# Will this change to a Trainium2 kernel pass its check?

The kernel runs 3 model parts in a row (beit, dsv2, gptneo) on the 8 cores of one Trainium2 chip. It is written with Tile and Bass and kept as a source tree under src/, which a build step joins into one file. The check builds it, runs it in the instruction-level simulator with the race detector on, and compares the outputs with a reference. The source before the change passes.

## The change

~~~diff
--- a/src/beit/attention.py
+++ b/src/beit/attention.py
@@ -1,32 +1,34 @@
 from concourse import mybir
+from src.beit.qkv import values
 from src.common.consts import first_column
 from src.common.order import NUMBER
 from src.common.sems import RING
 from src.common.softmax import attend
 ACT = mybir.ActivationFunctionType
-def run(nc, arena, c, t, s, at, values):
+SCORES = (0, 1, 2, 6)
+def run(nc, arena, c, t, s, at):
     bv = first_column("beit_b_v")
+    own = (slice(0, 64), slice(64, 128))
     for n in (NUMBER["beit.hank0"], NUMBER["beit.hank1"]):
         nc.tensor.wait_ge(s.ring[n % RING], 16 * (n // RING + 1))
-    def scores(n):
-        h, i = n // 4, n % 4
-        own, q = slice(h * 64, h * 64 + 64), slice(i * 128, (i + 1) * 128)
-        lo = 384 - 128 * i
-        nc.tensor.matmul(arena.bank(n % 3), c.flip[:], t.hank[:, h, lo:lo + 512], start=True, stop=False)
-        nc.tensor.matmul(arena.bank(n % 3), t.qT[own, q], t.kT[own, :], start=False, stop=True).then_inc(s.pe, 1)
-    def mix(h):
-        own = slice(h * 64, h * 64 + 64)
+    def scores(tiles):
+        for n in tiles:
+            lo = 384 - 128 * (n // 2)
+            nc.tensor.matmul(arena.bank(SCORES[n % 4]), c.flip[:], t.hank[:, n % 2, lo:lo + 512], start=True, stop=False)
+        for n in tiles:
+            q = slice(n // 2 * 128, n // 2 * 128 + 128)
+            nc.tensor.matmul(arena.bank(SCORES[n % 4]), t.qT[own[n % 2], q], t.kT[own[n % 2], :], start=False, stop=True).then_inc(s.pe, 1)
+    def mix(_):
         for r in range(4):
-            mm = nc.tensor.matmul(arena.banks[4 + h][own, :], t.v[:, r, own], t.pt[:, h, r, :], start=r == 0, stop=r == 3)
+            for h in range(2):
+                mm = nc.tensor.matmul(arena.banks[4][own[h], :], t.v[:, r, own[h]], t.pt[:, h, r, :], start=r == 0, stop=r == 3)
         mm.then_inc(s.pe, 1)
-    def leave(h):
-        own = slice(h * 64, h * 64 + 64)
-        nc.scalar.activation(t.mixT[own, :], arena.banks[4 + h][own, :], ACT.Identity,
-                             bias=c.cols_a[own, bv:bv + 1], scale=1.0).then_inc(s.act, 1)
-    nc.tensor.wait_ge(s.dve, at[2])
+    def leave(_):
+        nc.scalar.activation(t.mixT[:], arena.bank(4), ACT.Identity, bias=c.cols_a[:, bv:bv + 1], scale=1.0).then_inc(s.act, 1)
+    nc.tensor.wait_ge(s.dve, at[2] - 1)
     nc.tensor.wait_ge(s.act, at[1])
-    at, left = attend(nc, arena, c, s, at, [512] * 8, scores, t.p, t.small[:, 8:40], (3, 7),
-                      lambda n: t.pt[:, n // 4, :, n % 4 * 128:n % 4 * 128 + 128], (0, 1, 2, 4, 5, 6), {0: (5, (2, 3)), 1: (8, (6, 7))}, mix, leave, 6,
-                      lambda at: values(nc, arena, t, s, at))
+    at, left = attend(nc, arena, c, s, at, [512] * 8, SCORES, 2, scores, t.p, t.small[:, 8:40], (3, 7),
+                      lambda n: t.pt[:, n % 2, :, n // 2 * 128:n // 2 * 128 + 128], (0, 1, 2, 4, 5, 6), {0: (8, (6, 7))}, mix, leave,
+                      None, lambda n, pe, act: values(nc, arena, t, s, n, pe, act))
     return at
 
--- a/src/beit/qkv.py
+++ b/src/beit/qkv.py
@@ -21,23 +21,28 @@
                 mm.then_inc(s.pe, 1)
     for n, group in enumerate("ab"):
         turn_columns(nc, arena, c, s, group, 7 - n)
-        nc.vector.wait_ge(s.pe, pe + 3 + n)
-        keep_columns(nc, arena, c, s, group, 7 - n)
+    nc.vector.wait_ge(s.pe, pe + 3)
+    keep_columns(nc, arena, c, s, "a", 7)
     nc.vector.wait_ge(s.dve, dve + 1)
     nc.vector.tensor_scalar(t.qT[:], arena.bank(4), c.cols_a[:, bq:bq + 1], config.SCALE, ALU.add, ALU.mult).then_inc(s.dve, 1)
+    nc.vector.wait_ge(s.pe, pe + 4)
+    keep_columns(nc, arena, c, s, "b", 6)
     nc.scalar.wait_ge(s.dve, dve + 1)
     nc.scalar.activation(t.kT[:], arena.bank(5), ACT.Identity, bias=c.cols_a[:, bk:bk + 1], scale=1.0).then_inc(s.act, 1)
     return pe + 4, act + 1, dve + 3, pool
-def values(nc, arena, t, s, at):
-    pe, act, dve, pool = at
-    load = NUMBER["beit.wv"]
-    nc.tensor.wait_ge(s.ring[load % RING], 16 * (load // RING + 1))
-    for r in range(4):
-        for k in range(8):
-            mm = nc.tensor.matmul(arena.bank(7)[:, r * 128:(r + 1) * 128], t.hT[:, k, r * 128:(r + 1) * 128], t.wv[:, k, :],
-                                  start=k == 0, stop=k == 7)
+def values(nc, arena, t, s, r, pe, act):
+    if r == 0:
+        load = NUMBER["beit.wv"]
+        nc.tensor.wait_ge(s.ring[load % RING], 16 * (load // RING + 1))
+    if r > 3:
+        return pe, act
+    for k in range(8):
+        mm = nc.tensor.matmul(arena.bank(5)[:, r * 128:(r + 1) * 128], t.hT[:, k, r * 128:(r + 1) * 128], t.wv[:, k, :],
+                              start=k == 0, stop=k == 7)
+    if r < 3:
+        return pe, act
     mm.then_inc(s.pe, 1)
     nc.scalar.wait_ge(s.pe, pe + 1)
-    nc.scalar.copy(t.v[:, :, :], arena.bank(7).rearrange("p (r e) -> p r e", r=4)).then_inc(s.act, 1)
-    return pe + 1, act + 1, dve, pool
+    nc.scalar.copy(t.v[:, :, :], arena.bank(5).rearrange("p (r e) -> p r e", r=4)).then_inc(s.act, 1)
+    return pe + 1, act + 1
 
--- a/src/beit/stages.py
+++ b/src/beit/stages.py
@@ -36,9 +36,9 @@
         consts.load_first(nc, c, s, k.ins)
         consts.load_columns(nc, c, s, k.ins)
         at = norm_in.run(nc, arena, c, t, s)
-        done.update({(s.dve, at[2] + 1): [c.cols_a[:]], (s.dve, at[2] + 2): [c.cols_b[:]]})
+        done.update({(s.dve, at[2] + 1): [c.cols_a[:]], (s.dve, at[2] + 3): [c.cols_b[:]]})
         at = qkv.run(nc, arena, c, t, s, at)
-        at = mix.run(nc, arena, c, t, s, at, qkv.values)
+        at = mix.run(nc, arena, c, t, s, at)
         settle(done, s, at, [t.x, t.h, t.hT, t.stats, t.aggr, t.small, t.wq, t.wk, t.wv, t.qT, t.kT, t.v, t.p, t.pt, t.mixT, t.hank,
                              t.gb, c.eye, c.flip, c.ones, c.first, c.rows_a, c.rows_b, c.eps6, *arena.banks])
 def gains(k):
--- a/src/common/order.py
+++ b/src/common/order.py
@@ -4,9 +4,9 @@
     "dsv2.wkvr2", "dsv2.wkvr3", "dsv2.lift",
     "dsv2.wo",
     "dsv2.wg0",
-    "dsv2.wu0",
+    "dsv2.wu0", "dsv2.wg1",
     "gptneo.k0", "gptneo.k1",
-    "dsv2.wg1", "dsv2.wu1", "dsv2.sg1", "dsv2.su1", "dsv2.wd0", "dsv2.wd1", "dsv2.wd2", "dsv2.wd3",
+    "dsv2.wu1", "dsv2.sg1", "dsv2.su1", "dsv2.wd0", "dsv2.wd1", "dsv2.wd2", "dsv2.wd3",
     "gptneo.wq", "gptneo.wk", "gptneo.wv", "gptneo.v0", "gptneo.v1", "gptneo.bo", "gptneo.wo",
 )
 NUMBER = {name: n for n, name in enumerate(ORDER)}
--- a/src/common/softmax.py
+++ b/src/common/softmax.py
@@ -3,17 +3,21 @@
 ALU = mybir.AluOpType
 ACT = mybir.ActivationFunctionType
 AX = mybir.AxisListType
-def attend(nc, arena, c, s, at, widths, scores, p, m, turned, dst, on_act, after, mix, leave, idle=None, between=None):
+def attend(nc, arena, c, s, at, widths, ring, group, scores, p, m, turned, dst, on_act, after, mix, leave, idle=None, fill=None):
     pe, act, dve, pool = at
-    count = len(widths)
+    count, ahead = len(widths), len(ring) // group
     of_scores, of_exp, evac, left, due = {}, {}, {}, {}, []
-    for n in range(3):
-        scores(n)
-        pe += 1
-        of_scores[n] = pe
+    def form(g):
+        tiles = range(g * group, min((g + 1) * group, count))
+        scores(tiles)
+        for i, n in enumerate(tiles):
+            of_scores[n] = pe + i + 1
+        return len(tiles)
+    for g in range(ahead):
+        pe += form(g)
     for n in range(-1, count + 1):
         if n + 1 < count:
-            sb, pn, k = arena.bank((n + 1) % 3, widths[n + 1]), p[:, (n + 1) % 3, 0:widths[n + 1]], 4 * n + 4
+            sb, pn, k = arena.bank(ring[(n + 1) % len(ring)], widths[n + 1]), p[:, (n + 1) % 3, 0:widths[n + 1]], 4 * n + 4
             nc.vector.wait_ge(s.pe, of_scores[n + 1])
             nc.vector.tensor_reduce(m[:, k:k + 1], sb, AX.X, ALU.max, negate=True).then_inc(s.dve, 1)
             dve += 1
@@ -21,9 +25,6 @@
             nc.scalar.activation(pn, sb, ACT.Exp, bias=m[:, k:k + 1], scale=1.0, accum_out=m[:, k + 1:k + 2]).then_inc(s.act, 1)
             act += 1
             of_exp[n + 1] = act
-        if n == -1 and between:
-            pe, act, dve, pool = between((pe, act, dve, pool))
-            of_values = act
         if 0 <= n < count:
             pn, k, w = p[:, n % 3, 0:widths[n]], 4 * n, widths[n]
             nc.vector.wait_ge(s.act, of_exp[n])
@@ -34,18 +35,16 @@
             nc.tensor.wait_ge(s.dve, dve)
             if n >= 2:
                 nc.tensor.wait_ge(*evac[n - 2])
-            elif between:
-                nc.tensor.wait_ge(s.act, of_values)
             tp = arena.bank16(turned[n % 2])
             for r in range(w // 128):
                 turn = nc.tensor.transpose(tp[:, r * 128:(r + 1) * 128], pn[:, r * 128:(r + 1) * 128], c.eye[:])
             turn.then_inc(s.pe, 1)
             pe += 1
             of_turn = pe
-            if n + 3 < count:
-                scores(n + 3)
-                pe += 1
-                of_scores[n + 3] = pe
+            if (n + 1) % group == 0 and n + 1 + (ahead - 1) * group < count:
+                pe += form((n + 1) // group + ahead - 1)
+            if fill is not None:
+                pe, act = fill(n, pe, act)
             if idle is not None:
                 warm(nc, arena, c, idle, 1)
         for h, ready in due:
--- a/src/dsv2/attention.py
+++ b/src/dsv2/attention.py
@@ -8,7 +8,8 @@
         nc.vector.tensor_scalar(t.residg[:, m, :].rearrange("p (r c) -> p r c", r=6), t.resid[:, 2:8, m, :],
                                 c.cols_b[:, g + m:g + m + 1], None, ALU.mult)
 def run(nc, arena, c, t, s, at):
-    def scores(n):
+    def scores(tiles):
+        n = tiles[0]
         h, i = n // 3, n % 3
         q, out = slice(i * 128, (i + 1) * 128), arena.bank(n % 3, 128 * (i + 1))
         nc.tensor.matmul(out, t.qn[:, h, q], t.kn[:, h, 0:128 * (i + 1)], start=True, stop=False)
@@ -25,7 +26,7 @@
     nc.tensor.wait_ge(s.act, at[1])
     nc.tensor.wait_ge(s.dve, at[2])
     (pe, act, dve, pool), left = attend(
-        nc, arena, c, s, at, [128, 256, 384] * 2, scores, t.p, t.small[:, 4:28], (4, 7),
+        nc, arena, c, s, at, [128, 256, 384] * 2, (0, 1, 2), 1, scores, t.p, t.small[:, 4:28], (4, 7),
         lambda n: t.pt[:, n // 3, 0:n % 3 + 1, n % 3 * 128:n % 3 * 128 + 128], (1, 4), {0: (3, (1, 2)), 1: (6, (4, 5))}, mix, leave)
     return (pe, act, dve, pool), left[0]
 
--- a/src/dsv2/stages.py
+++ b/src/dsv2/stages.py
@@ -15,6 +15,8 @@
         scatter(cc, 2, beit.flat(t.resid), b.y0T[:].rearrange("p d (s k) c -> p (d s) (k c)", k=2))
         done = {}
         with tc.tile_critical(name="dsv2_entry", done=done):
+            nc.sync.wait_ge(s.pe, 2)
+            k.load(done, "dsv2.wu0", "dsv2.wg1")
             warm(nc, arena, c, 6, 4)
             at = latents.norm(nc, arena, c, t, s)
             at = latents.turn(nc, arena, c, t, s, at)
@@ -24,11 +26,8 @@
             settle(done, s, at, [t.wqc, t.latn, t.ktmp, t.krot, t.kcs, t.small, t.hT0, t.hT1, t.qn, t.qr, t.qtab,
                                  c.eye, c.ones, c.cols_b, c.eps6, *arena.banks])
         gather(cc, 3, beit.flat(t.lat), t.lsrc[:].rearrange("p k c -> p (k c)"))
-        beit.rows(k)
         done = {}
         with tc.tile_critical(name="dsv2_mix", done=done):
-            nc.sync.wait_ge(s.pe, 1)
-            k.load(done, "dsv2.wu0", "dsv2.wu0")
             warm(nc, arena, c, 0, 10)
             at = lift.run(nc, arena, c, t, s)
             at, first = mix.run(nc, arena, c, t, s, at)
@@ -37,6 +36,7 @@
                                  c.eye, c.ones, c.mask, c.cols_b, *arena.banks])
         for h, (dst, src) in enumerate(((t.mix0, t.mixs0), (t.mix1, t.mixs1))):
             gather(cc, 4 + h, dst[:], src[:])
+        beit.rows(k)
 def experts(k):
     nc, tc, arena, c, s, t = k.nc, k.tc, k.arena, k.c, k.s, k.d
     with tc.collective(replica_groups=EVERY, shared_outs=[x[:] for x in (t.xg0, t.xg1, t.ssall, t.x2all)], sems=4) as cc:
@@ -58,7 +58,7 @@
     done = {}
     with tc.tile_critical(name="dsv2_up", done=done):
         nc.sync.wait_ge(s.pe, 1)
-        k.load(done, "dsv2.wg1", "gptneo.wo")
+        k.load(done, "dsv2.wu1", "gptneo.wo")
         warm(nc, arena, c, 7, 3)
         at = hidden.up(nc, arena, c, t, s)
         settle(done, s, at, [t.xg0, t.xg1, t.wg, t.wu, t.ssall, t.rst, t.rstg, t.gates, t.t1, t.t2, t.sil, t.hid, c.ones, c.eye, c.ones32,
~~~

## Review

The diff splits the two keep_columns steps in src/beit/qkv.py around the qT write and moves the recorded count of c.cols_b in src/beit/stages.py from 2 to 3. Where are keep_columns, turn_columns, cols_a, cols_b, rows_a and rows_b defined and used, so that each wait on these copies can be checked?

~~~text
$ grep -rnE 'keep_columns|turn_columns|cols_a|cols_b|rows_a|rows_b|beit\.rows|def rows' src
src/gptneo/stages.py:21:        settle(done, s, at, [t.xT, t.sums, t.cen, t.sq, k.c.ones32, k.c.cols_b, k.arena.banks[5]])
src/gptneo/stages.py:30:        settle(done, s, at, [t.sums, t.cen, t.hT, k.c.ones32, k.c.cols_b, k.c.eps5, k.arena.banks[6]])
src/gptneo/stages.py:58:def rows_out(k):
src/gptneo/norm.py:21:    return c.cols_b[:, at:at + 16].unsqueeze(2).broadcast_to([128, 16, 16])
src/common/consts.py:13:    "const.rows_a": ("const", 2048, [P, P], BF16),
src/common/consts.py:14:    "const.rows_b": ("const", 2304, [P, P], BF16),
src/common/consts.py:15:    "const.cols_a": ("const", 2560, [P, 64], F32),
src/common/consts.py:16:    "const.cols_b": ("const", 2816, [P, 64], F32),
src/common/consts.py:49:    for group, rows, sem in (("a", c.rows_a, s.cols_a), ("b", c.rows_b, s.cols_b)):
src/common/consts.py:57:def turn_columns(nc, arena, c, s, group, bank):
src/common/consts.py:59:    rows, sem = (c.rows_a, s.cols_a) if group == "a" else (c.rows_b, s.cols_b)
src/common/consts.py:62:def keep_columns(nc, arena, c, s, group, bank):
src/common/consts.py:64:    cols = c.cols_a if group == "a" else c.cols_b
src/common/sems.py:7:        self.cols_a, self.cols_b = tc.alloc_semaphore("cols_a"), tc.alloc_semaphore("cols_b")
src/beit/stages.py:30:        settle(done, s, at, [t.xres, t.bob, t.lsa, t.xown, t.bls, c.cols_a])
src/beit/stages.py:39:        done.update({(s.dve, at[2] + 1): [c.cols_a[:]], (s.dve, at[2] + 2): [c.cols_b[:]]})
src/beit/stages.py:43:                             t.gb, c.eye, c.flip, c.ones, c.first, c.rows_a, c.rows_b, c.eps6, *arena.banks])
src/beit/stages.py:48:        settle(done, k.s, at, [k.d.diag, k.c.eye, k.c.cols_b])
src/beit/stages.py:68:                                 c.cols_a, c.eps6, *[arena.banks[i] for i in (0, 2, 3, 4, 5, 7)]])
src/beit/stages.py:82:            settle(done, s, at, [t.wdn, t.hid, c.cols_a, c.ones, c.eye, *arena.banks])
src/beit/stages.py:93:                                 c.eye, c.ones, c.cols_a, c.cols_b, c.eps6, *arena.banks])
src/beit/stages.py:94:def rows(k):
src/beit/mlp.py:22:        nc.scalar.activation(t.hid[:, m, :], arena.bank(UP[m]), ACT.Gelu_apprx_tanh, bias=c.cols_a[:, b + m:b + m + 1],
src/beit/finish.py:15:        last = nc.vector.scalar_tensor_tensor(t.y0T[:, 0, k, :], y[:, (k % 2) * 64:(k % 2 + 1) * 64], c.cols_a[:, ls + k:ls + k + 1],
src/beit/finish.py:22:        gains = c.cols_b[:, g + 8 * half + 2 * p:g + 8 * half + 2 * p + 2].unsqueeze(2).broadcast_to([128, 2, 64])
src/beit/attention.py:25:                             bias=c.cols_a[own, bv:bv + 1], scale=1.0).then_inc(s.act, 1)
src/beit/out_proj.py:12:    nc.vector.tensor_tensor(t.bls[:], c.cols_a[:, bd:bd + 8], c.cols_a[:, ls:ls + 8], ALU.mult)
src/beit/out_proj.py:62:            gain, bias = c.cols_a[:, g + j:g + j + 1], c.cols_a[:, b + j:b + j + 1]
src/beit/qkv.py:4:from src.common.consts import first_column, keep_columns, turn_columns
src/beit/qkv.py:23:        turn_columns(nc, arena, c, s, group, 7 - n)
src/beit/qkv.py:25:        keep_columns(nc, arena, c, s, group, 7 - n)
src/beit/qkv.py:27:    nc.vector.tensor_scalar(t.qT[:], arena.bank(4), c.cols_a[:, bq:bq + 1], config.SCALE, ALU.add, ALU.mult).then_inc(s.dve, 1)
src/beit/qkv.py:29:    nc.scalar.activation(t.kT[:], arena.bank(5), ACT.Identity, bias=c.cols_a[:, bk:bk + 1], scale=1.0).then_inc(s.act, 1)
src/dsv2/stages.py:25:                                 c.eye, c.ones, c.cols_b, c.eps6, *arena.banks])
src/dsv2/stages.py:27:        beit.rows(k)
src/dsv2/stages.py:37:                                 c.eye, c.ones, c.mask, c.cols_b, *arena.banks])
src/dsv2/stages.py:50:            settle(done, s, at, [t.wo, t.mix0, t.mix1, t.resid, t.residg, t.x2T, t.sq, t.ssrow, c.ones, c.eye, c.cols_b,
src/dsv2/latents.py:51:                            c.cols_b[:, g:g + 4].unsqueeze(2).broadcast_to([128, 4, 64]), ALU.mult)
src/dsv2/attention.py:9:                                c.cols_b[:, g + m:g + m + 1], None, ALU.mult)
src/dsv2/weights.py:10:        d = nc.gpsimd.tensor_scalar(t.diag[:, k, :], c.eye[:], c.cols_b[:, g + k:g + k + 1], None, ALU.mult)
(41 lines in all)
~~~

The result showed the two functions defined at src/common/consts.py lines 57 and 62, called in src/beit/qkv.py with bank 7 minus n, and beit.rows called in src/dsv2/stages.py line 27. In the change tile 3 of the scores uses bank 6, and the tensor wait drops to at[2] - 1. Which engine, bank columns and increment does each of the two functions use, and what are the group tables?

~~~text
$ cat -n src/common/consts.py | sed -n '1,72p'
1	from concourse import mybir
2	from src.common.arena import BF16, F32, P
3	ALU = mybir.AluOpType
4	MASKED = -(2.0 ** 100)
5	TABLE = {
6	    "const.eye": ("const", 0, [P, P], BF16),
7	    "const.flip": ("const", 256, [P, P], BF16),
8	    "const.ones": ("const", 512, [P, P], BF16),
9	    "const.mask": ("const", 768, [P, P], BF16),
10	    "const.eye32": ("const", 1024, [P, P], F32),
11	    "const.ones32": ("const", 1536, [P, P], F32),
12	    "const.halves": ("const", 10240, [P, P], F32),
13	    "const.rows_a": ("const", 2048, [P, P], BF16),
14	    "const.rows_b": ("const", 2304, [P, P], BF16),
15	    "const.cols_a": ("const", 2560, [P, 64], F32),
16	    "const.cols_b": ("const", 2816, [P, 64], F32),
17	    "const.first": ("const", 3136, [P, 2, 8], BF16),
18	    "const.eps6": ("const", 3072, [P, 1], F32),
19	    "const.eps5": ("const", 3104, [P, 1], F32),
20	}
21	COLUMNS = {
22	    "a": [("beit_b_q", 1), ("beit_b_k", 1), ("beit_b_v", 1), ("beit_g_m", 8),
23	          ("beit_b_m", 8), ("beit_b_up", 4), ("beit_b_down", 8), ("beit_ls_m", 8)],
24	    "b": [("dsv2_g_a", 16), ("dsv2_g_c", 4), ("dsv2_g_m", 2), ("gptneo_g_a", 16), ("gptneo_b_a", 16)],
25	}
26	def first_column(name):
27	    for group in COLUMNS.values():
28	        at = 0
29	        for key, n in group:
30	            if key == name:
31	                return at
32	            at += n
33	    raise KeyError(name)
34	def build(nc, c):
35	    g = nc.gpsimd
36	    g.memset(c.ones[:], 1.0)
37	    g.memset(c.ones32[:], 1.0)
38	    g.affine_select(c.eye[:], c.ones[:], [[-1, P]], ALU.is_equal, 0.0, base=0, channel_multiplier=1)
39	    g.affine_select(c.flip[:], c.ones[:], [[1, P]], ALU.is_equal, 0.0, base=1 - P, channel_multiplier=1)
40	    g.affine_select(c.eye32[:], c.ones32[:], [[-1, P]], ALU.is_equal, 0.0, base=0, channel_multiplier=1)
41	    g.memset(c.halves[:], 0.0)
42	    for at in (-64, 0, 64):
43	        g.affine_select(c.halves[:], c.halves[:], [[-1, P]], ALU.not_equal, 0.5, base=at, channel_multiplier=1)
44	    g.memset(c.eps6[:], 1e-6)
45	    g.memset(c.eps5[:], 1e-5)
46	    g.memset(c.mask[:], 0.0)
47	    g.affine_select(c.mask[:], c.mask[:], [[-1, P]], ALU.is_ge, MASKED, base=0, channel_multiplier=1)
48	def load_columns(nc, c, s, ins):
49	    for group, rows, sem in (("a", c.rows_a, s.cols_a), ("b", c.rows_b, s.cols_b)):
50	        at = 0
51	        for key, n in COLUMNS[group]:
52	            nc.scalar.dma_start(rows[at:at + n, :], ins[key][:].rearrange("(k p) -> k p", p=P)).then_inc(sem, 16)
53	            at += n
54	def load_first(nc, c, s, ins):
55	    for n, key in enumerate(("beit_g_a", "beit_b_a")):
56	        nc.scalar.dma_start(c.first[:, n, :], ins[key][:].rearrange("(p k) -> p k", k=8)).then_inc(s.first, 16)
57	def turn_columns(nc, arena, c, s, group, bank):
58	    n = sum(n for _, n in COLUMNS[group])
59	    rows, sem = (c.rows_a, s.cols_a) if group == "a" else (c.rows_b, s.cols_b)
60	    nc.tensor.wait_ge(sem, 16 * len(COLUMNS[group]))
61	    nc.tensor.transpose(arena.bank16(bank)[:, 0:n], rows[0:n, :], c.eye[0:n, 0:n]).then_inc(s.pe, 1)
62	def keep_columns(nc, arena, c, s, group, bank):
63	    n = sum(n for _, n in COLUMNS[group])
64	    cols = c.cols_a if group == "a" else c.cols_b
65	    nc.vector.tensor_copy(cols[:, 0:n], arena.bank16(bank)[:, 0:n]).then_inc(s.dve, 1)
~~~

Lines 57 to 65 show that keep_columns is a vector copy out of the given bank, adding 1 to s.dve, and turn_columns a tensor transpose into it. The hazard named here: bank 6 may be overwritten by tile 3 before the cols_b copy reads it. Does src/beit/qkv.py use dve unchanged from entry, what waits precede its tensor work, and which banks does it write?

~~~text
$ cat -n src/beit/qkv.py | sed -n '1,44p'
1	from concourse import mybir
2	from src.beit import config
3	from src.beit.norm_in import ON_ACT
4	from src.common.consts import first_column, keep_columns, turn_columns
5	from src.common.order import NUMBER
6	from src.common.sems import RING
7	ALU = mybir.AluOpType
8	ACT = mybir.ActivationFunctionType
9	def run(nc, arena, c, t, s, at):
10	    pe, act, dve, pool = at
11	    bq, bk = first_column("beit_b_q"), first_column("beit_b_k")
12	    for n in (NUMBER["beit.wq"], NUMBER["beit.wk"]):
13	        nc.tensor.wait_ge(s.ring[n % RING], 16 * (n // RING + 1))
14	    for k in range(8):
15	        on_act = sum(j in ON_ACT for j in range(k + 1))
16	        nc.tensor.wait_ge(s.act, act - 4 + on_act)
17	        nc.tensor.wait_ge(s.dve, dve - 4 + k + 1 - on_act)
18	        for bank, w in ((4, t.wq), (5, t.wk)):
19	            mm = nc.tensor.matmul(arena.bank(bank), w[:, k, :], t.hT[:, k, :], start=k == 0, stop=k == 7)
20	            if k == 7:
21	                mm.then_inc(s.pe, 1)
22	    for n, group in enumerate("ab"):
23	        turn_columns(nc, arena, c, s, group, 7 - n)
24	        nc.vector.wait_ge(s.pe, pe + 3 + n)
25	        keep_columns(nc, arena, c, s, group, 7 - n)
26	    nc.vector.wait_ge(s.dve, dve + 1)
27	    nc.vector.tensor_scalar(t.qT[:], arena.bank(4), c.cols_a[:, bq:bq + 1], config.SCALE, ALU.add, ALU.mult).then_inc(s.dve, 1)
28	    nc.scalar.wait_ge(s.dve, dve + 1)
29	    nc.scalar.activation(t.kT[:], arena.bank(5), ACT.Identity, bias=c.cols_a[:, bk:bk + 1], scale=1.0).then_inc(s.act, 1)
30	    return pe + 4, act + 1, dve + 3, pool
31	def values(nc, arena, t, s, at):
32	    pe, act, dve, pool = at
33	    load = NUMBER["beit.wv"]
34	    nc.tensor.wait_ge(s.ring[load % RING], 16 * (load // RING + 1))
35	    for r in range(4):
36	        for k in range(8):
37	            mm = nc.tensor.matmul(arena.bank(7)[:, r * 128:(r + 1) * 128], t.hT[:, k, r * 128:(r + 1) * 128], t.wv[:, k, :],
38	                                  start=k == 0, stop=k == 7)
39	    mm.then_inc(s.pe, 1)
40	    nc.scalar.wait_ge(s.pe, pe + 1)
41	    nc.scalar.copy(t.v[:, :, :], arena.bank(7).rearrange("p (r e) -> p r e", r=4)).then_inc(s.act, 1)
42	    return pe + 1, act + 1, dve, pool
~~~

Lines 10 to 30 use dve from entry: cols_a copy is dve+1, and after the change qT is dve+2 and the cols_b copy from bank 6 dve+3; the tensor work writes banks 4 and 5, then 7 and 6. A tensor wait for dve+2 leaves that last copy out. Does src/common/softmax.py put any other tensor wait ahead of tile 3, and how are due, evac and mix ordered for t.v?

~~~text
$ cat -n src/common/softmax.py | sed -n '1,75p'
1	from concourse import mybir
2	from src.common.warm import warm
3	ALU = mybir.AluOpType
4	ACT = mybir.ActivationFunctionType
5	AX = mybir.AxisListType
6	def attend(nc, arena, c, s, at, widths, scores, p, m, turned, dst, on_act, after, mix, leave, idle=None, between=None):
7	    pe, act, dve, pool = at
8	    count = len(widths)
9	    of_scores, of_exp, evac, left, due = {}, {}, {}, {}, []
10	    for n in range(3):
11	        scores(n)
12	        pe += 1
13	        of_scores[n] = pe
14	    for n in range(-1, count + 1):
15	        if n + 1 < count:
16	            sb, pn, k = arena.bank((n + 1) % 3, widths[n + 1]), p[:, (n + 1) % 3, 0:widths[n + 1]], 4 * n + 4
17	            nc.vector.wait_ge(s.pe, of_scores[n + 1])
18	            nc.vector.tensor_reduce(m[:, k:k + 1], sb, AX.X, ALU.max, negate=True).then_inc(s.dve, 1)
19	            dve += 1
20	            nc.scalar.wait_ge(s.dve, dve)
21	            nc.scalar.activation(pn, sb, ACT.Exp, bias=m[:, k:k + 1], scale=1.0, accum_out=m[:, k + 1:k + 2]).then_inc(s.act, 1)
22	            act += 1
23	            of_exp[n + 1] = act
24	        if n == -1 and between:
25	            pe, act, dve, pool = between((pe, act, dve, pool))
26	            of_values = act
27	        if 0 <= n < count:
28	            pn, k, w = p[:, n % 3, 0:widths[n]], 4 * n, widths[n]
29	            nc.vector.wait_ge(s.act, of_exp[n])
30	            nc.vector.reciprocal(m[:, k + 2:k + 3], m[:, k + 1:k + 2]).then_inc(s.dve, 1)
31	            nc.vector.wait_ge(s.dve, dve + 1)
32	            nc.vector.tensor_scalar(pn, pn, m[:, k + 2:k + 3], None, ALU.mult).then_inc(s.dve, 1)
33	            dve += 2
34	            nc.tensor.wait_ge(s.dve, dve)
35	            if n >= 2:
36	                nc.tensor.wait_ge(*evac[n - 2])
37	            elif between:
38	                nc.tensor.wait_ge(s.act, of_values)
39	            tp = arena.bank16(turned[n % 2])
40	            for r in range(w // 128):
41	                turn = nc.tensor.transpose(tp[:, r * 128:(r + 1) * 128], pn[:, r * 128:(r + 1) * 128], c.eye[:])
42	            turn.then_inc(s.pe, 1)
43	            pe += 1
44	            of_turn = pe
45	            if n + 3 < count:
46	                scores(n + 3)
47	                pe += 1
48	                of_scores[n + 3] = pe
49	            if idle is not None:
50	                warm(nc, arena, c, idle, 1)
51	        for h, ready in due:
52	            nc.scalar.wait_ge(s.pe, ready)
53	            leave(h)
54	            act += 1
55	            left[h] = act
56	        due = []
57	        if n >= 1:
58	            w = widths[n - 1]
59	            src = arena.bank16(turned[(n - 1) % 2])[:, 0:w].rearrange("p (r t) -> p r t", t=128)
60	            if n - 1 in on_act:
61	                nc.scalar.wait_ge(s.pe, before_turn)
62	                nc.scalar.copy(dst(n - 1), src).then_inc(s.act, 1)
63	                act += 1
64	                evac[n - 1] = (s.act, act)
65	            else:
66	                nc.vector.wait_ge(s.pe, before_turn)
67	                nc.vector.tensor_copy(dst(n - 1), src).then_inc(s.dve, 1)
68	                dve += 1
69	                evac[n - 1] = (s.dve, dve)
70	        if n >= 0:
71	            before_turn = of_turn
72	        for h, (last, tiles) in after.items():
73	            if n == last:
74	                for i in tiles:
75	                    nc.tensor.wait_ge(*evac[i])
~~~

Lines 10 to 13 and 14 to 18 show no tensor wait before the opening scores, so tile 3 has no other guard there; lines 72 to 75 take evac waits ahead of mix. The diff also loads dsv2.wu0 and dsv2.wg1 in dsv2_entry and moves beit.rows. What do src/dsv2/stages.py's blocks hold around those loads, and which waits and tiles stand there?

~~~text
$ cat -n src/dsv2/stages.py | sed -n '1,75p'
1	from contextlib import contextmanager
2	from src.beit import stages as beit
3	from src.common.exchange import EVERY, gather, scatter
4	from src.common.sems import settle
5	from src.common.warm import warm
6	from src.dsv2 import attention as mix
7	from src.dsv2 import config, down as out_sums, experts as hidden, finish as total, latents, lift, out_proj, query, weights
8	from src.gptneo import stages as gptneo
9	def attention(k):
10	    nc, tc, arena, c, s, t, b = k.nc, k.tc, k.arena, k.c, k.s, k.d, k.b
11	    land = [t.hT0, t.hT1, t.resid, t.lat, t.mix0, t.mix1]
12	    with tc.collective(replica_groups=EVERY, shared_outs=[x[:] for x in land], sems=6) as cc:
13	        for n, (dst, src) in enumerate(((t.hT0, b.h00), (t.hT1, b.h01))):
14	            gather(cc, n, beit.flat(dst), src[:].rearrange("p k c -> p (k c)"))
15	        scatter(cc, 2, beit.flat(t.resid), b.y0T[:].rearrange("p d (s k) c -> p (d s) (k c)", k=2))
16	        done = {}
17	        with tc.tile_critical(name="dsv2_entry", done=done):
18	            warm(nc, arena, c, 6, 4)
19	            at = latents.norm(nc, arena, c, t, s)
20	            at = latents.turn(nc, arena, c, t, s, at)
21	            done[(s.dve, at[2])] = [t.lsrc[:]]
22	            query.first_half(nc, arena, t)
23	            at = query.second_half(nc, arena, t, s, at)
24	            settle(done, s, at, [t.wqc, t.latn, t.ktmp, t.krot, t.kcs, t.small, t.hT0, t.hT1, t.qn, t.qr, t.qtab,
25	                                 c.eye, c.ones, c.cols_b, c.eps6, *arena.banks])
26	        gather(cc, 3, beit.flat(t.lat), t.lsrc[:].rearrange("p k c -> p (k c)"))
27	        beit.rows(k)
28	        done = {}
29	        with tc.tile_critical(name="dsv2_mix", done=done):
30	            nc.sync.wait_ge(s.pe, 1)
31	            k.load(done, "dsv2.wu0", "dsv2.wu0")
32	            warm(nc, arena, c, 0, 10)
33	            at = lift.run(nc, arena, c, t, s)
34	            at, first = mix.run(nc, arena, c, t, s, at)
35	            done[(s.act, first)] = [t.mixs0[:]]
36	            settle(done, s, at, [t.lat, t.latv, t.lift, t.kn, t.v, t.qn, t.qr, t.p, t.pt, t.small, t.mixs1, t.resid, t.residg,
37	                                 c.eye, c.ones, c.mask, c.cols_b, *arena.banks])
38	        for h, (dst, src) in enumerate(((t.mix0, t.mixs0), (t.mix1, t.mixs1))):
39	            gather(cc, 4 + h, dst[:], src[:])
40	def experts(k):
41	    nc, tc, arena, c, s, t = k.nc, k.tc, k.arena, k.c, k.s, k.d
42	    with tc.collective(replica_groups=EVERY, shared_outs=[x[:] for x in (t.xg0, t.xg1, t.ssall, t.x2all)], sems=4) as cc:
43	        done = {}
44	        with tc.tile_critical(name="dsv2_out", done=done):
45	            nc.sync.wait_ge(s.pe, 1)
46	            k.load(done, "gptneo.k0", "gptneo.k1")
47	            warm(nc, arena, c, 3, 16)
48	            at = out_proj.run(nc, arena, c, t, s)
49	            done.update({(s.dve, 1): [t.xgs0[:]], (s.dve, 4): [t.xgs1[:]], (s.dve, 5): [t.x2T[:]]})
50	            settle(done, s, at, [t.wo, t.mix0, t.mix1, t.resid, t.residg, t.x2T, t.sq, t.ssrow, c.ones, c.eye, c.cols_b,
51	                                 *[arena.banks[i] for i in (0, 1, 2, 3)]])
52	        gather(cc, 0, t.xg0[:], t.xgs0[:])
53	        gather(cc, 1, t.xg1[:], t.xgs1[:])
54	        gather(cc, 2, t.ssall[:], t.ssrow[:], "R p c -> S (R p) c")
55	        gather(cc, 3, t.x2all[:], t.x2T[:, :, 368:384], "R p m c -> S p R m c")
56	    gptneo.keys(k, 0)
57	    gptneo.keys(k, 1)
58	    done = {}
59	    with tc.tile_critical(name="dsv2_up", done=done):
60	        nc.sync.wait_ge(s.pe, 1)
61	        k.load(done, "dsv2.wg1", "gptneo.wo")
62	        warm(nc, arena, c, 7, 3)
63	        at = hidden.up(nc, arena, c, t, s)
64	        settle(done, s, at, [t.xg0, t.xg1, t.wg, t.wu, t.ssall, t.rst, t.rstg, t.gates, t.t1, t.t2, t.sil, t.hid, c.ones, c.eye, c.ones32,
65	                             c.eps6, *[arena.banks[i] for i in (0, 1, 2, 3, 4, 7)]])
66	@contextmanager
67	def sums(k):
68	    t, g = k.d, k.g
69	    land = [t.yall0, t.yall1, t.y16all, t.y1all0, t.y1all1, g.mixall, g.oall]
70	    with k.tc.collective(replica_groups=EVERY, shared_outs=[x[:] for x in land] + [k.rows0[:, :]], sems=8) as cc:
71	        yield cc
72	def last_tokens(k, cc):
73	    nc, arena, s, t = k.nc, k.arena, k.s, k.d
74	    done = {}
75	    with k.tc.tile_critical(name="dsv2_last", done=done):
~~~

Line 30 waits for one s.pe step before loading dsv2.wu0, and line 61 loads dsv2.wg1 in dsv2_up; the change pulls both into dsv2_entry behind s.pe 2. This opens an overlap hazard: their bytes may still be in use in dsv2_entry or earlier. Where does the source place these tiles and their neighbours, by region and offset?

~~~text
$ grep -rnE '^ +"(dsv2|beit)\.[a-zA-Z0-9_]+": ?\(' src
src/beit/plan.py:3:    "beit.wq": ("early", 0, [128, 8, 128], BF16),
src/beit/plan.py:4:    "beit.wk": ("early", 2048, [128, 8, 128], BF16),
src/beit/plan.py:5:    "beit.wv": ("early", 4096, [128, 8, 128], BF16),
src/beit/plan.py:6:    "beit.wo": ("early", 6144, [128, 8, 1024], BF16),
src/beit/plan.py:7:    "beit.wup": ("early", 22528, [128, 8, 512], BF16),
src/beit/plan.py:8:    "beit.wdn": ("early", 30720, [128, 4, 1024], BF16),
src/beit/plan.py:9:    "beit.hank": ("early", 38912, [128, 2, 896], BF16),
src/beit/plan.py:10:    "beit.x": ("down", 0, [128, 4, 1024], BF16),
src/beit/plan.py:11:    "beit.h": ("down", 8192, [128, 4, 1024], BF16),
src/beit/plan.py:12:    "beit.hT": ("down", 16384, [128, 8, 512], BF16),
src/beit/plan.py:13:    "beit.qT": ("down", 24576, [128, 512], BF16),
src/beit/plan.py:14:    "beit.kT": ("down", 25600, [128, 512], BF16),
src/beit/plan.py:15:    "beit.v": ("down", 26624, [128, 4, 128], BF16),
src/beit/plan.py:16:    "beit.mixT": ("down", 27648, [128, 512], BF16),
src/beit/plan.py:17:    "beit.pt": ("down", 8192, [128, 2, 4, 512], BF16),
src/beit/plan.py:18:    "beit.p": ("gate", 0, [128, 3, 512], BF16),
src/beit/plan.py:19:    "beit.x1": ("down", 16384, [128, 512], F32),
src/beit/plan.py:20:    "beit.hn": ("down", 18432, [128, 512], BF16),
src/beit/plan.py:21:    "beit.bob": ("up", 0, [128, 512], BF16),
src/beit/plan.py:22:    "beit.xown": ("up", 1024, [128, 512], BF16),
src/beit/plan.py:23:    "beit.lsa": ("up", 2048, [128, 512], BF16),
src/beit/plan.py:24:    "beit.xres": ("up", 3072, [128, 512], F32),
src/beit/plan.py:25:    "beit.hs0": ("act", 8192, [128, 4, 64], BF16),
src/beit/plan.py:26:    "beit.hs1": ("act", 8704, [128, 4, 64], BF16),
src/beit/plan.py:27:    "beit.x1bT": ("act", 9216, [128, 8, 64], F32),
src/beit/plan.py:28:    "beit.hall0": ("up", 10240, [128, 8, 4, 64], BF16),
src/beit/plan.py:29:    "beit.hall1": ("up", 14336, [128, 8, 4, 64], BF16),
src/beit/plan.py:30:    "beit.yall0": ("up", 18432, [128, 8, 2, 64], BF16),
src/beit/plan.py:31:    "beit.yall1": ("up", 20480, [128, 8, 2, 64], BF16),
src/beit/plan.py:32:    "beit.yall2": ("up", 22528, [128, 8, 2, 64], BF16),
src/beit/plan.py:33:    "beit.yall3": ("up", 24576, [128, 8, 2, 64], BF16),
src/beit/plan.py:34:    "beit.mixr": ("up", 26624, [128, 8, 64], BF16),
src/beit/plan.py:35:    "beit.ysrc0": ("down", 8192, [128, 8, 2, 64], BF16),
src/beit/plan.py:36:    "beit.ysrc1": ("down", 10240, [128, 8, 2, 64], BF16),
src/beit/plan.py:37:    "beit.ysrc2": ("down", 12288, [128, 8, 2, 64], BF16),
src/beit/plan.py:38:    "beit.ysrc3": ("down", 14336, [128, 8, 2, 64], BF16),
src/beit/plan.py:39:    "beit.hid": ("down", 24576, [128, 4, 512], BF16),
src/beit/plan.py:40:    "beit.y0T": ("act", 11264, [128, 2, 8, 64], BF16),
src/beit/plan.py:41:    "beit.h00": ("act", 8192, [128, 4, 64], BF16),
src/beit/plan.py:42:    "beit.h01": ("act", 8704, [128, 4, 64], BF16),
(113 lines in all)
~~~

The printed part held 40 placements, all of beit: pt sits on down bytes 8192 to 16384, apart from hT from 16384, so the values matmuls may read hT while pt fills; the dsv2 placements lay beyond the cut. Where do tiles of the regions gate and up lie in the other plans, dsv2.wu and dsv2.wg among them?

~~~text
$ grep -rnE '^ +"(dsv2|gptneo)\.[a-zA-Z0-9_]+": ?\("(gate|up)"|^REGIONS|NUMBER\[.dsv2.w[ug]' src
src/gptneo/plan.py:10:    "gptneo.oall": ("gate", 16384, [16, 8, 256], BF16),
src/gptneo/plan.py:11:    "gptneo.mixall": ("gate", 20480, [128, 8, 32], BF16),
src/gptneo/plan.py:12:    "gptneo.xT": ("up", 20480, [128, 16, 16], BF16),
src/gptneo/plan.py:13:    "gptneo.cen": ("up", 20992, [128, 16, 16], F32),
src/gptneo/plan.py:14:    "gptneo.sq": ("up", 22016, [128, 16, 16], F32),
src/gptneo/plan.py:15:    "gptneo.hT": ("up", 23040, [128, 16, 16], BF16),
src/gptneo/plan.py:16:    "gptneo.sums": ("up", 23552, [128, 4, 16], F32),
src/gptneo/plan.py:17:    "gptneo.qf": ("up", 23808, [128, 32], F32),
src/gptneo/plan.py:18:    "gptneo.qb": ("up", 23936, [128, 32], BF16),
src/gptneo/plan.py:19:    "gptneo.vn": ("up", 24000, [128, 32], F32),
src/gptneo/plan.py:20:    "gptneo.prod": ("up", 24128, [128, 32], F32),
src/gptneo/plan.py:21:    "gptneo.sT": ("up", 24256, [128, 32], F32),
src/gptneo/plan.py:22:    "gptneo.pT": ("up", 24384, [128, 32], BF16),
src/gptneo/plan.py:23:    "gptneo.mix": ("up", 24448, [128, 32], BF16),
src/gptneo/plan.py:24:    "gptneo.small": ("up", 24512, [32, 16], F32),
src/gptneo/plan.py:25:    "gptneo.diag": ("up", 24576, [32, 32], F32),
src/gptneo/plan.py:26:    "gptneo.p": ("up", 24704, [32, 128], BF16),
src/gptneo/plan.py:27:    "gptneo.o": ("up", 24960, [16, 256], BF16),
src/gptneo/plan.py:28:    "gptneo.xr": ("up", 25472, [128, 2, 16], BF16),
src/common/arena.py:5:REGIONS = {
src/dsv2/plan.py:8:    "dsv2.wg": ("gate", 0, [128, 16, 880], BF16),
src/dsv2/plan.py:9:    "dsv2.wu": ("up", 0, [128, 16, 880], BF16),
src/dsv2/plan.py:54:    "dsv2.yall0": ("gate", 0, [128, 8, 512], BF16),
src/dsv2/plan.py:55:    "dsv2.yall1": ("gate", 8192, [128, 8, 256], BF16),
src/dsv2/plan.py:56:    "dsv2.y16all": ("gate", 12288, [128, 8, 256], BF16),
src/dsv2/plan.py:57:    "dsv2.y1all0": ("up", 0, [128, 2, 8, 256], BF16),
src/dsv2/plan.py:58:    "dsv2.y1all1": ("up", 8192, [128, 1, 8, 256], BF16),
src/dsv2/plan.py:59:    "dsv2.y16r": ("gate", 20992, [128, 512], BF16),
src/dsv2/plan.py:60:    "dsv2.y16s": ("gate", 22016, [128, 16, 16], BF16),
src/dsv2/plan.py:61:    "dsv2.y1T0": ("gate", 25088, [128, 2, 256], BF16),
src/dsv2/plan.py:62:    "dsv2.y1T1": ("gate", 26112, [128, 2, 128], BF16),
src/dsv2/plan.py:63:    "dsv2.y1n0": ("gate", 26624, [128, 2, 256], BF16),
src/dsv2/plan.py:64:    "dsv2.y1n1": ("gate", 27648, [128, 1, 256], BF16),
~~~

The plan puts dsv2.wu at up 0 and dsv2.wg at gate 0, each 128 x 16 x 880 in BF16, over beit.p in gate and the beit hall and yall tiles in up. What does k.load do with the tiles, the ring and the load order, and where is each range of names loaded and each warm or settle defined?

~~~text
$ grep -rnE 'k\.load\(|def load|def settle|def warm|class .*:|ORDER|RING|def gather|def scatter' src
src/gptneo/norm.py:6:def gathered(nc, arena, c, t, d, s):
src/gptneo/attention.py:3:from src.common.sems import RING
src/gptneo/attention.py:46:        nc.tensor.wait_ge(s.ring[load % RING], 16 * (load // RING + 1))
src/gptneo/weights.py:2:from src.common.sems import RING
src/gptneo/weights.py:6:    nc.tensor.wait_ge(s.ring[load % RING], 16 * (load // RING + 1))
src/gptneo/out_proj.py:4:from src.common.sems import RING
src/gptneo/out_proj.py:12:    nc.tensor.wait_ge(s.ring[load % RING], 16 * (load // RING + 1))
src/gptneo/out_proj.py:19:    nc.vector.wait_ge(s.ring[load % RING], 16 * (load // RING + 1))
src/gptneo/loads.py:3:def loads(t, ins):
src/gptneo/qkv.py:3:from src.common.sems import RING
src/gptneo/qkv.py:10:        nc.tensor.wait_ge(s.ring[load % RING], 16 * (load // RING + 1))
src/schedule.py:13:class Kernel:
src/schedule.py:24:    def load(self, done, first, last):
src/common/warm.py:1:def warm(nc, arena, c, bank, n):
src/common/arena.py:16:class Arena:
src/common/arena.py:33:class Names:
src/common/stream.py:1:from src.common.order import NUMBER, ORDER
src/common/stream.py:2:from src.common.sems import RING
src/common/stream.py:5:        dst, src, tensor = loads[ORDER[n]]
src/common/stream.py:6:        if n >= RING:
src/common/stream.py:7:            nc.sync.wait_ge(s.ring[n % RING], 16 * (n // RING))
src/common/stream.py:8:        nc.sync.dma_start(dst, src).then_inc(s.ring[n % RING], 16)
src/common/order.py:1:ORDER = (
src/common/order.py:12:NUMBER = {name: n for n, name in enumerate(ORDER)}
src/common/consts.py:48:def load_columns(nc, c, s, ins):
src/common/consts.py:54:def load_first(nc, c, s, ins):
src/common/exchange.py:3:def gather(cc, n, dst, src, pattern="R p c -> S p R c"):
src/common/exchange.py:8:def scatter(cc, n, dst, src, pattern="R p S c -> S p R c"):
src/common/sems.py:1:RING = 24
src/common/sems.py:2:class Sems:
src/common/sems.py:8:        self.ring = [tc.alloc_semaphore(f"ring{i}") for i in range(RING)]
src/common/sems.py:9:def settle(done, s, at, tensors):
src/beit/stages.py:17:        k.load(done, "beit.x0", "dsv2.wkvr1")
src/beit/stages.py:59:            k.load(done, "dsv2.wkvr2", "dsv2.lift")
src/beit/stages.py:75:            k.load(done, "dsv2.wo", "dsv2.wo")
src/beit/stages.py:89:            k.load(done, "dsv2.wg0", "dsv2.wg0")
src/beit/norm_in.py:3:from src.common.sems import RING
src/beit/norm_in.py:11:    nc.vector.wait_ge(s.ring[load % RING], 16 * (load // RING + 1))
src/beit/mlp.py:5:from src.common.sems import RING
src/beit/mlp.py:11:    nc.tensor.wait_ge(s.ring[load % RING], 16 * (load // RING + 1))
(68 lines in all)
~~~

The result placed Kernel.load at src/schedule.py line 24 and showed the four ranges loaded in src/beit/stages.py, wg0 in line 89 among them, with the ring wait in src/common/stream.py line 7. The new order wu0, wg1, k0, k1, wu1 agrees with the moved ranges. What does load mark as done, and are the s counts fresh in each critical block?

~~~text
$ cat -n src/schedule.py | sed -n '1,60p'
1	from src.beit import stages as beit
2	from src.common import consts, stream
3	from src.common.arena import BF16, Arena, Names
4	from src.common.sems import Sems
5	from src.dsv2 import stages as dsv2
6	from src.dsv2 import loads as dsv2_loads
7	from src.dsv2 import plan as dsv2_plan
8	from src.beit import loads as beit_loads
9	from src.beit import plan as beit_plan
10	from src.gptneo import loads as gptneo_loads
11	from src.gptneo import plan as gptneo_plan
12	from src.gptneo import stages as gptneo
13	class Kernel:
14	    def __init__(self, tc, ins, outs):
15	        self.tc, self.nc, self.ins, self.outs = tc, tc.nc, ins, outs
16	        self.arena = Arena(tc.nc)
17	        self.c = Names(self.arena, consts.TABLE)
18	        self.s = Sems(tc)
19	        self.b = Names(self.arena, beit_plan.TABLE)
20	        self.d = Names(self.arena, dsv2_plan.TABLE)
21	        self.g = Names(self.arena, gptneo_plan.TABLE)
22	        self.rows0 = tc.nc.dram_tensor("y0_rows", [512, 1024], BF16)
23	        self.loads = beit_loads.loads(self.b, ins) | dsv2_loads.loads(self.d, ins) | gptneo_loads.loads(self.g, ins)
24	    def load(self, done, first, last):
25	        stream.issue(self.nc, self.s, self.loads, done, first, last)
26	def run(tc, ins, outs):
27	    k = Kernel(tc, ins, outs)
28	    beit.start(k)
29	    beit.attention(k)
30	    beit.gains(k)
31	    beit.feed_forward(k)
32	    dsv2.attention(k)
33	    dsv2.experts(k)
34	    with dsv2.sums(k) as cc:
35	        dsv2.last_tokens(k, cc)
36	        beit.output(k, cc, 7)
37	        dsv2.down(k, 0, range(3))
38	        gptneo.arrived(k)
39	        dsv2.down(k, 0, range(3, 5))
40	        gptneo.centred(k)
41	        dsv2.down(k, 0, range(5, 7))
42	        gptneo.scaled(k)
43	        dsv2.down(k, 0, range(7, 8))
44	        dsv2.spread(k, cc, 0)
45	        gptneo.projections(k)
46	        dsv2.down(k, 1, range(3))
47	        gptneo.probabilities(k)
48	        dsv2.down(k, 1, range(3, 6))
49	        gptneo.attention(k, cc)
50	        dsv2.add_up(k, 0)
51	        dsv2.down(k, 1, range(6, 8))
52	        dsv2.spread(k, cc, 1)
53	        dsv2.finish(k, cc, 0)
54	        gptneo.output(k, cc)
55	        dsv2.add_up(k, 1)
56	        dsv2.finish(k, cc, 1)
57	        gptneo.rows_out(k)
~~~

Line 25, the body of load, calls stream.issue; the semaphore objects are built once at line 18, and these lines did not show whether counts restart per critical block. Which blocks of src/beit/stages.py use the hall, yall and mixr tiles, what surrounds the load at line 89, and what does rows do?

~~~text
$ cat -n src/beit/stages.py | sed -n '50,110p'
50	    nc, tc, arena, c, s, t = k.nc, k.tc, k.arena, k.c, k.s, k.b
51	    land = [t.mixr, t.hall0, t.hall1, t.yall0, t.yall1, t.yall2, t.yall3]
52	    with tc.collective(replica_groups=EVERY, shared_outs=[x[:] for x in land], sems=7) as cc:
53	        scatter(cc, 0, t.mixr[:], t.mixT[:], "R p (S c) -> S p R c")
54	        dsv2.fold_query(k)
55	        residual(k)
56	        done = {}
57	        with tc.tile_critical(name="beit_out", done=done):
58	            nc.sync.wait_ge(s.pe, 1)
59	            k.load(done, "dsv2.wkvr2", "dsv2.lift")
60	            warm(nc, arena, c, 4, 8)
61	            at = out_proj.project(nc, arena, t, s)
62	            warm(nc, arena, c, 4, 8)
63	            at = out_proj.norm(nc, arena, c, t, s, at)
64	            done[(s.act, at[1])] = [t.hs0[:]]
65	            done[(s.dve, at[2])] = [t.hs1[:]]
66	            at = out_proj.turn_residual(nc, arena, c, t, s, at)
67	            settle(done, s, at, [t.mixr, t.wo, t.lsa, t.xres, t.x1, t.stats, t.aggr, t.small, t.hn, t.x1bT, t.bls, c.eye, c.eye32, c.halves, c.ones,
68	                                 c.cols_a, c.eps6, *[arena.banks[i] for i in (0, 2, 3, 4, 5, 7)]])
69	        for p in range(2):
70	            gather(cc, 1 + p, flat((t.hall0, t.hall1)[p]), (t.hs0, t.hs1)[p][:].rearrange("p k c -> p (k c)"))
71	        dsv2.tables(k)
72	        done = {}
73	        with tc.tile_critical(name="beit_mlp", done=done):
74	            nc.sync.wait_ge(s.pe, 1)
75	            k.load(done, "dsv2.wo", "dsv2.wo")
76	            warm(nc, arena, c, 6, 12)
77	            at = mlp.up(nc, arena, c, t, s)
78	            done[(s.pe, at[0])] = [t.wup[:], t.hall0[:], t.hall1[:]]
79	            at = mlp.down(nc, arena, t, s, at)
80	            for p, y in enumerate((t.ysrc0, t.ysrc1, t.ysrc2, t.ysrc3)):
81	                done.setdefault((s.act, at[1] - 6 + 2 * p), []).append(y[:])
82	            settle(done, s, at, [t.wdn, t.hid, c.cols_a, c.ones, c.eye, *arena.banks])
83	        for p in range(4):
84	            scatter(cc, 3 + p, flat((t.yall0, t.yall1, t.yall2, t.yall3)[p]), flat((t.ysrc0, t.ysrc1, t.ysrc2, t.ysrc3)[p]))
85	        done = {}
86	        with tc.tile_critical(name="beit_end", done=done):
87	            nc.scalar.preload_act_table_set("natural_log_exp_and_others")
88	            nc.sync.wait_ge(s.pe, 2)
89	            k.load(done, "dsv2.wg0", "dsv2.wg0")
90	            at = finish.run(nc, arena, c, t, k.d, s)
91	            done.update({(s.dve, at[2] - 1): [t.h00[:]], (s.dve, at[2]): [t.h01[:]]})
92	            settle(done, s, at, [t.yall0, t.yall1, t.yall2, t.yall3, t.y0T, t.y0g, t.x1bT, t.sq, t.rinv, k.d.wkvr, k.d.small,
93	                                 c.eye, c.ones, c.cols_a, c.cols_b, c.eps6, *arena.banks])
94	def rows(k):
95	    t, s, done = k.b, k.s, {}
96	    with k.tc.tile_critical(name="beit_rows", done=done):
97	        at = finish.natural(k.nc, k.arena, k.c, t, s)
98	        settle(done, s, at, [t.y0T, t.y0, k.c.eye, k.arena.banks[3]])
99	def output(k, cc, n):
100	    nc, t = k.nc, k.b
101	    gather(cc, n, k.rows0[:, :], t.y0[:], "R p c -> S (R p) c")
102	    nc.sync.dma_start(k.outs[0][:, :], k.rows0[:, :])
~~~

Lines 88 to 98 show wg0 loaded behind s.pe 2, the yall tiles in up settled in beit_end before dsv2_entry, and rows reading t.y0T (act 11264, 2048 bytes) into t.y0 after the move past dsv2_mix. Does any dsv2 tile written by dsv2_entry or dsv2_mix share the y0T bytes, or the gate and up bytes of the early loads?

~~~text
$ cat -n src/dsv2/plan.py | sed -n '1,76p'
1	from src.common.arena import BF16, F32
2	TABLE = {
3	    "dsv2.wqr": ("raw", 0, [128, 16, 384], BF16),
4	    "dsv2.wkvr": ("raw", 12288, [128, 16, 576], BF16),
5	    "dsv2.wqc": ("attn", 0, [128, 8, 512], BF16),
6	    "dsv2.lift": ("attn", 17408, [128, 4, 512], BF16),
7	    "dsv2.wo": ("attn", 21504, [128, 16, 256], BF16),
8	    "dsv2.wg": ("gate", 0, [128, 16, 880], BF16),
9	    "dsv2.wu": ("up", 0, [128, 16, 880], BF16),
10	    "dsv2.wd": ("down", 0, [128, 7, 2048], BF16),
11	    "dsv2.diag": ("act", 2048, [128, 16, 128], BF16),
12	    "dsv2.qtab": ("const", 3200, [128, 384], F32),
13	    "dsv2.cs": ("const", 4736, [128, 3, 128], BF16),
14	    "dsv2.kcs": ("const", 5504, [64, 128], BF16),
15	    "dsv2.gates": ("const", 5760, [128, 2, 384], BF16),
16	    "dsv2.lsrc": ("const", 7296, [128, 5, 64], BF16),
17	    "dsv2.latn": ("const", 7936, [64, 512], BF16),
18	    "dsv2.krot": ("const", 8960, [64, 2, 64], BF16),
19	    "dsv2.ktmp": ("const", 9216, [64, 2, 64], F32),
20	    "dsv2.small": ("const", 9728, [128, 64], F32),
21	    "dsv2.hT0": ("early", 0, [128, 8, 4, 64], BF16),
22	    "dsv2.hT1": ("early", 4096, [128, 8, 4, 64], BF16),
23	    "dsv2.lat": ("early", 8192, [128, 8, 5, 64], BF16),
24	    "dsv2.mix0": ("early", 13312, [128, 8, 384], BF16),
25	    "dsv2.mix1": ("early", 19456, [128, 8, 384], BF16),
26	    "dsv2.resid": ("early", 25600, [128, 8, 2, 64], BF16),
27	    "dsv2.qn": ("early", 27648, [128, 2, 384], BF16),
28	    "dsv2.qr": ("early", 29184, [128, 2, 384], BF16),
29	    "dsv2.kn": ("early", 30720, [128, 2, 384], BF16),
30	    "dsv2.v": ("early", 32256, [128, 3, 256], BF16),
31	    "dsv2.pt": ("early", 33792, [128, 2, 3, 384], BF16),
32	    "dsv2.p": ("early", 38400, [128, 3, 384], BF16),
33	    "dsv2.latv": ("act", 2048, [128, 4, 384], BF16),
34	    "dsv2.mixs0": ("act", 5120, [128, 384], BF16),
35	    "dsv2.mixs1": ("act", 5888, [128, 384], BF16),
36	    "dsv2.x2T": ("raw", 24576, [128, 2, 384], F32),
37	    "dsv2.residg": ("act", 6656, [128, 2, 384], BF16),
38	    "dsv2.xgs0": ("act", 8192, [128, 384], BF16),
39	    "dsv2.xgs1": ("act", 8960, [128, 384], BF16),
40	    "dsv2.sq": ("act", 9728, [128, 2, 384], BF16),
41	    "dsv2.ssrow": ("act", 11264, [1, 384], F32),
42	    "dsv2.xg0": ("early", 0, [128, 8, 384], BF16),
43	    "dsv2.xg1": ("early", 6144, [128, 8, 384], BF16),
44	    "dsv2.x2all": ("early", 12288, [128, 8, 2, 16], F32),
45	    "dsv2.ssall": ("early", 40960, [8, 384], F32),
46	    "dsv2.rst": ("early", 27648, [128, 384], F32),
47	    "dsv2.rstg": ("early", 29184, [128, 2, 384], F32),
48	    "dsv2.t1": ("early", 32256, [128, 2, 384], F32),
49	    "dsv2.t2": ("early", 35328, [128, 2, 384], F32),
50	    "dsv2.sil": ("early", 38400, [128, 2, 384], BF16),
51	    "dsv2.hid": ("act", 0, [128, 7, 384], BF16),
52	    "dsv2.ysrc0": ("early", 13312, [128, 8, 512], BF16),
53	    "dsv2.ysrc1": ("early", 21504, [128, 8, 256], BF16),
54	    "dsv2.yall0": ("gate", 0, [128, 8, 512], BF16),
55	    "dsv2.yall1": ("gate", 8192, [128, 8, 256], BF16),
56	    "dsv2.y16all": ("gate", 12288, [128, 8, 256], BF16),
57	    "dsv2.y1all0": ("up", 0, [128, 2, 8, 256], BF16),
58	    "dsv2.y1all1": ("up", 8192, [128, 1, 8, 256], BF16),
59	    "dsv2.y16r": ("gate", 20992, [128, 512], BF16),
60	    "dsv2.y16s": ("gate", 22016, [128, 16, 16], BF16),
61	    "dsv2.y1T0": ("gate", 25088, [128, 2, 256], BF16),
62	    "dsv2.y1T1": ("gate", 26112, [128, 2, 128], BF16),
63	    "dsv2.y1n0": ("gate", 26624, [128, 2, 256], BF16),
64	    "dsv2.y1n1": ("gate", 27648, [128, 1, 256], BF16),
65	}
~~~

Among the printed placements, y0T at act 11264 is shared by ssrow, named in dsv2_out, while dsv2_mix names act tiles below 8192; wu and wg cover beit tiles in up and gate. The place of t.y0 was not shown and stays open. Which steps of src/dsv2/latents.py raise s.pe, so that the wait for 2 ahead of the early load can end?

~~~text
$ cat -n src/dsv2/latents.py | sed -n '1,60p'
1	from concourse import mybir
2	from src.common.consts import first_column
3	from src.common.order import NUMBER
4	from src.common.sems import RING
5	ALU = mybir.AluOpType
6	ACT = mybir.ActivationFunctionType
7	def project(nc, arena, b, t, s, p):
8	    for part in (p // 2 * 2, p // 2 * 2 + 1) if p % 2 == 0 else ():
9	        load = NUMBER[f"dsv2.wkvr{part}"]
10	        nc.tensor.wait_ge(s.ring[load % RING], 16 * (load // RING + 1))
11	    nc.tensor.wait_ge(s.dve, 3 * p + 3)
12	    last = []
13	    for out, cols in ((arena.bank(0, rows=64), slice(0, 512)), (arena.bank(3, 64, rows=64), slice(512, 576))):
14	        for k in (2 * p, 2 * p + 1):
15	            for half in range(2):
16	                mm = nc.tensor.matmul(out, b.y0g[:, half, k, :], t.wkvr[:, 8 * half + k, cols],
17	                                      start=k == 0 and half == 0, stop=k == 7 and half == 1)
18	        last.append(mm)
19	    return last
20	def norm(nc, arena, c, t, s):
21	    lat, rot = arena.bank(0, rows=64), arena.bank(3, 64, rows=64)
22	    root, total, k512, scale = (t.small[0:64, i:i + 1] for i in range(4))
23	    nc.scalar.activation(k512, root, ACT.Square, scale=512.0 ** -0.5).then_inc(s.act, 1)
24	    nc.scalar.activation(t.latn[:], lat, ACT.Square, accum_out=total).then_inc(s.act, 1)
25	    nc.scalar.wait_ge(s.act, 2)
26	    nc.scalar.activation(total, total, ACT.Ln, bias=c.eps6[0:64, :], scale=k512).then_inc(s.act, 1)
27	    nc.scalar.wait_ge(s.act, 3)
28	    nc.scalar.activation(total, total, ACT.Exp, scale=-0.5).then_inc(s.act, 1)
29	    nc.vector.scalar_tensor_tensor(t.ktmp[:, 0, :], rot, root, t.kcs[:, 0:64], ALU.mult, ALU.mult)
30	    nc.vector.scalar_tensor_tensor(t.ktmp[:, 1, 0:32], rot[:, 32:64], root, t.kcs[:, 64:96], ALU.mult, ALU.mult)
31	    nc.vector.scalar_tensor_tensor(t.ktmp[:, 1, 32:64], rot[:, 0:32], root, t.kcs[:, 96:128], ALU.mult, ALU.mult).then_inc(s.dve, 1)
32	    nc.vector.wait_ge(s.dve, 1)
33	    for d in range(2):
34	        add = nc.vector.tensor_tensor(t.krot[:, d, :], t.ktmp[:, 0, :], t.ktmp[:, 1, :], ALU.add)
35	    add.then_inc(s.dve, 1)
36	    nc.vector.wait_ge(s.act, 4)
37	    nc.vector.tensor_tensor(scale, root, total, ALU.mult).then_inc(s.dve, 1)
38	    nc.vector.wait_ge(s.dve, 3)
39	    nc.vector.tensor_scalar(t.latn[:], lat, scale, None, ALU.mult).then_inc(s.dve, 1)
40	    return 0, 4, 4, 0
41	def turn(nc, arena, c, t, s, at):
42	    pe, act, dve, pool = at
43	    g = first_column("dsv2_g_c")
44	    tp = arena.bank16(5)
45	    nc.tensor.wait_ge(s.dve, dve)
46	    for k in range(4):
47	        nc.tensor.transpose(tp[:, k * 64:(k + 1) * 64], t.latn[:, k * 128:(k + 1) * 128], c.eye[0:64, 0:64])
48	    nc.tensor.transpose(tp[:, 256:320], t.krot[:, :, :].rearrange("p d c -> p (d c)"), c.eye[0:64, 0:64]).then_inc(s.pe, 1)
49	    nc.vector.wait_ge(s.pe, pe + 1)
50	    nc.vector.tensor_tensor(t.lsrc[:, 0:4, :], tp[:, 0:256].rearrange("p (k t) -> p k t", k=4),
51	                            c.cols_b[:, g:g + 4].unsqueeze(2).broadcast_to([128, 4, 64]), ALU.mult)
52	    nc.vector.tensor_copy(t.lsrc[:, 4, :], tp[:, 256:320]).then_inc(s.dve, 1)
53	    return pe + 1, act, dve + 1, pool
~~~

The latents.py lines show one s.pe step, line 48; they did not show a second, so the wait for 2 likely ends in query code but stays open. The overwrite of bank 6 is settled by lines that were read. Does the check report a data race between the tile 3 scores matmul and the cols_b copy?

## Verdict

1. The change groups BEiT scores, adds bank 6 for tile 3, moves the cols_b copy after the qT write, and lowers the tensor wait to at[2] - 1.
2. Before: scores used banks 0 to 2, and the tensor engine waited for at[2] = dve + 3, which covered both keep_columns copies and qT.
3. Now s.dve reaches dve+1 with the cols_a copy, dve+2 with qT, dve+3 with the cols_b copy, which reads bank 6 (keep_columns, consts.py 62 to 65). The tensor wait is dve+2. The wait on at[1] is for kT, which itself waits for dve+1. Neither covers the copy.
4. attend forms groups 0 and 1 with no wait between, so the flip matmul of tile 3 writes 512 columns of bank 6 over the columns being copied. The transpose into bank 6 is earlier on the tensor engine, but the vector read is unordered: a write after read race. This weighs most and fires.
5. Closed: bank 4 (qT is dve+2), bank 5 (kT is at[1]), p reuse (the evacuation of tile n-2 precedes exp n+1 on scalar or vector), mix reading v (the v copy precedes evac[6] on scalar). The load order matches the moved ranges.
6. Open: the second s.pe step in dsv2_entry, the place of y0 after moving beit.rows, Tile's ordering of the early wu0 and wg1 loads, interleaved accumulation in bank 4, and the detector's own code. They weigh less than step 4.

Forecast: data race.

## The check

~~~text
tile_stack_beit_dsv2_gptneo.py: 44 modules, 1669 lines
E   concourse.bass_interp.WorkerRaceCondition: Worker process crashed during simulation: 1 (exit code 1), 2 (exit code 1), 3 (exit code 1), 4 (exit code 1), 5 (exit code 1), 6 (exit code 1), 7 (exit code 1), 8 (exit code 1)
E   Worker 1 raised bass_rust.PsumBankConflict: PSUM bank conflict (core 0): PE WRITE(bank6) and the earlier DVE READ(bank6) both use PSUM bank 6, partitions 0-31, and nothing orders them: the earlier instruction is DVE instruction #24 and engine PE is only synchronized with DVE instructions through #23. Two engines may not access one 2048-byte PSUM bank within the same 32-partition quadrant at the same time, reads included and whether or not their bytes overlap (here partitions 0-127 on DVE and 0-127 on PE): the bank is one single-ported RAM per partition and the hardware does not arbitrate. On trn2 the NEFF runs to completion and NRT reports TRAINIUM_NC_ERROR_TYPE_PSUM_COLLISION (NRT_EXEC_COMPLETED_WITH_ERR, code 1004), a colliding read can return corrupted data and a colliding Activation or DVE write is mostly dropped; measured for every pairing of a PE write, an Activation read or write and a DVE read or write in one block, clean across quadrants and across banks. Order the two with a semaphore wait, or put them on different banks. (neuron-cc's scheduler fences such pairs, in a p
E   Prior Instruction I-527 : DVE TensorCopy wait:S[pe]>=8 out=[dt.float32@timed_kernel/const.cols_b_104_set:[[64, 128], [1, 54]]] in=[dt.bfloat16@bank6_set:[[1024, 128], [1, 54]]]  update:S[dve]++1 layer=timed_kernel
E   Current Instruction I-539 :  PE Matmult out=[dt.float32@bank6_set:[[512, 128], [1, 512]]] in=[dt.bfloat16@timed_kernel/beit.hank_114_set+1152:[[1792, 128], [1, 512]], dt.bfloat16@timed_kernel/const.flip_95_set:[[128, 128], [1, 128]]] start_tensor_calc=True stop_tensor_calc=False tile_size=(128, 128) tile_position=(0, 0)  layer=timed_kernel
E   Prior READ AP: PhysicalAccessPattern(ap=[[1024, 128], [1, 54]], offset=0, dtype=dt.bfloat16, dynamic_ap_info=None, memref='bank6', memsetref='bank6_set', shape_register=None, bass_ap=None)
E   Current WRITE AP: PhysicalAccessPattern(ap=[[512, 128], [1, 512]], offset=0, dtype=dt.float32, dynamic_ap_info=None, memref='bank6', memsetref='bank6_set', shape_register=None, bass_ap=None)
E   Prior Instruction Traceback:
E     File "test_sim_stack_beit_dsv2_gptneo.py", line 1161, in test_tile_stack_beit_dsv2_gptneo
E       _rtest()
E     File "test_sim_stack_beit_dsv2_gptneo.py", line 867, in test_tile_stack_beit_dsv2_gptneo
E       _ret = tile_stack_beit_dsv2_gptneo_kernel(tc, ins, outs)
E     File "src/main.py:6, in tile_stack_beit_dsv2_gptneo_kernel
E       schedule__run(tc, ins, outs)
E     File "src/schedule.py:29, in schedule__run
E       beit_stages__attention(k)
E     File "src/beit/stages.py:40, in beit_stages__attention
E       at = beit_qkv__run(nc, arena, c, t, s, at)
E     File "src/beit/qkv.py:29, in beit_qkv__run
E       common_consts__keep_columns(nc, arena, c, s, "b", 6)
E     File "src/common/consts.py:65, in common_consts__keep_columns
E       nc.vector.tensor_copy(cols[:, 0:n], arena.bank16(bank)[:, 0:n]).then_inc(s.dve, 1)
E   Current Instruction Traceback:
E     File "test_sim_stack_beit_dsv2_gptneo.py", line 1161, in test_tile_stack_beit_dsv2_gptneo
E       _rtest()
E     File "test_sim_stack_beit_dsv2_gptneo.py", line 867, in test_tile_stack_beit_dsv2_gptneo
E       _ret = tile_stack_beit_dsv2_gptneo_kernel(tc, ins, outs)
E     File "src/main.py:6, in tile_stack_beit_dsv2_gptneo_kernel
E       schedule__run(tc, ins, outs)
E     File "src/schedule.py:29, in schedule__run
E       beit_stages__attention(k)
E     File "src/beit/stages.py:41, in beit_stages__attention
E       at = beit_attention__run(nc, arena, c, t, s, at)
E     File "src/beit/attention.py:30, in beit_attention__run
E       at, left = common_softmax__attend(nc, arena, c, s, at, [512] * 8, beit_attention__SCORES, 2, scores, t.p, t.small[:, 8:40], (3, 7),
E     File "src/common/softmax.py:17, in common_softmax__attend
E       pe += form(g)
E     File "src/common/softmax.py:12, in form
E       scores(tiles)
E     File "src/beit/attention.py:17, in scores
E       nc.tensor.matmul(arena.bank(beit_attention__SCORES[n % 4]), c.flip[:], t.hank[:, n % 2, lo:lo + 512], start=True, stop=False)
E   (The other workers' errors are in this exception's `raised`, and on stderr.)
1 failed
~~~

## Finding the cause

The check answered yes: it reports a PSUM bank 6 conflict between the tile 3 flip matmul and the cols_b copy, with PE synchronized with DVE through instruction 23 while the copy is 24. The message and the printed lines decide the cause. Does a wait for at[2] ahead of tile 3 alone cure it, leaving tiles 0 to 2 to start early?

The message is PsumBankConflict: the PE write of bank 6, a flip by hank matmul in src/beit/attention.py line 17, is not ordered after the DVE read of bank 6, the cols_b copy of src/common/consts.py line 65. The change orders the vector work as cols_a copy (dve+1), qT (dve+2), cols_b copy (dve+3), and qkv.run returns dve+3. The new line waiting for at[2] - 1 holds the tensor engine only to dve+2, which matches PE being synchronized through DVE instruction 23 while the copy is 24. attend then forms tiles 0 to 3 without another wait, and SCORES puts tile 3 on bank 6. Lowering the wait while adding bank 6 and moving the cols_b copy after the qT write set off the conflict.

~~~diff
--- a/src/beit/attention.py
+++ b/src/beit/attention.py
@@ -14,6 +14,8 @@
     def scores(tiles):
         for n in tiles:
             lo = 384 - 128 * (n // 2)
+            if n == 3:
+                nc.tensor.wait_ge(s.dve, at[2])
             nc.tensor.matmul(arena.bank(SCORES[n % 4]), c.flip[:], t.hank[:, n % 2, lo:lo + 512], start=True, stop=False)
         for n in tiles:
             q = slice(n // 2 * 128, n // 2 * 128 + 128)
~~~

The bank 6 conflict goes away, because the first matmul of tile 3 now waits for dve+3, while tiles 0, 1 and 2 on banks 0, 1 and 2 keep the earlier start. The kernel likely passes, with the early loads and the moved rows block the points left unproved.

~~~text
tile_stack_beit_dsv2_gptneo.py: 44 modules, 1671 lines
Relative error of output 0 in the simulator: 3.509e-03
Relative error of output 1 in the simulator: 5.953e-03
Relative error of output 2 in the simulator: 6.323e-03
1 passed
~~~

## Why

In src/beit/qkv.py the change puts the cols_b copy, a vector read of PSUM bank 6, after the qT write, making it step dve+3 of s.dve. In src/beit/attention.py it puts score tile 3 on bank 6 and lowers the tensor wait to at[2] - 1, which is dve+2. Nothing then ordered tile 3's flip matmul after that read: the check raised WorkerRaceCondition with PsumBankConflict, PE being synchronized with DVE through instruction 23 while the copy was 24. With only a wait for at[2] added right before that matmul, the check passed.

In these runs the bank 6 matmul failed behind a wait one s.dve step short of that bank's vector copy and held behind a wait reaching it; the earlier source waited for at[2] before its opening scores, on banks 0 to 2.

Read before the verdict: src/common/consts.py:1-72, src/beit/qkv.py:1-44, src/common/softmax.py:1-75, src/dsv2/stages.py:1-75, src/schedule.py:1-60, src/beit/stages.py:50-110, src/dsv2/plan.py:1-76, src/dsv2/latents.py:1-60.
